# Will this change to a Trainium2 kernel pass its check?

The kernel runs 3 model parts in a row (internlm, longf, tinymoe) on the 8 cores of one Trainium2 chip. It is written with Tile and Bass and kept as a source tree under src/, which a build step joins into one file. The check builds it, runs it in the instruction-level simulator with the race detector on, and compares the outputs with a reference. The source before the change passes.

## The change

~~~diff
--- a/src/common/memory.py
+++ b/src/common/memory.py
@@ -4,7 +4,8 @@
 X_OWN = WEIGHTS2 + 23_040
 Y_ALL = X_OWN + 2560
 PARTS = Y_ALL + 8192
-BIASES = PARTS + 6144 + 1024
+FIRST = PARTS + 6144
+BIASES = FIRST + 4096
 WORK = BIASES + 1792
 WORK_END = END
 EARLY = C
--- a/src/internlm/attention.py
+++ b/src/internlm/attention.py
@@ -4,6 +4,7 @@
 from src.common.types import BF16, F32, P
 from src.internlm.config import HEAD, QUERIES, SCALE, TILES
 BANK_TILES = 4
+LATER = (0, TILES - 1)
 def score(k, plan, i, g):
     ring = k.pairs if i < BANK_TILES else k.wide
     out = ring.take("score", [P, i + 1, P], F32)
@@ -13,28 +14,29 @@
         k.nc.tensor.matmul(out[:, first:last, :], lhsT=query, rhs=keys[:, first:last, :], start=True, stop=last <= i)
     chain(k.nc, out[:, i, :], [(k.consts.ident[:], k.consts.upto[:])], start=False)
     return out
+def score_heads(k, plan, i):
+    plan.scores[i] = [score(k, plan, i, g)[:].rearrange("t j r -> t (j r)") for g in range(QUERIES)]
 def begin_weights(k, plan, i):
-    scores = [score(k, plan, i, g)[:].rearrange("t j r -> t (j r)") for g in range(QUERIES)]
     tiles = plan.weighted[i] = [plan.weights.take() for _ in range(QUERIES)]
     flat = [t[:].rearrange("t j r -> t (j r)")[:, : (i + 1) * P] for t in tiles]
     plan.scored[i] = flat, plan.small.take()[:]
-    exponents(k.nc, flat, scores, SCALE, plan.scored[i][1])
+    exponents(k.nc, flat, plan.scores[i], SCALE, plan.scored[i][1])
 def end_weights(k, plan, i):
     normalize(k.nc, *plan.scored[i])
 def weigh(k, plan, i):
+    score_heads(k, plan, i)
     begin_weights(k, plan, i)
     end_weights(k, plan, i)
-def flip_weights(k, plan, i):
+def flip_weights(k, plan, i, engines=("dve", "act")):
     count = i + 1
     turned = plan.weightsT.take()
-    turns = k.pairs if count == TILES else k.turns
-    for g, engine in enumerate(("dve", "act")):
-        bank = turns.take("turn", [P, count, P], BF16)
+    for g, engine in enumerate(engines):
+        bank = (k.flips if i in LATER else k.turns).take("turn", [P, count, P], BF16)
         flip(k.nc, bank, [plan.weighted[i][g][:, j, :] for j in range(count)], k.consts.ident)
         copy(k.nc, engine, turned[:, :count, g, :], bank[:])
     plan.weighted[i] = turned
 def mix_values(k, link, plan, i):
-    out = (k.sums if i == TILES - 1 else k.mixes).take("mix", [HEAD, QUERIES, P], F32)
+    out = (k.sums if i in LATER else k.mixes).take("mix", [HEAD, QUERIES, P], F32)
     chain(k.nc, out[:], [(plan.v[:, j, :], plan.weighted[i][:, j]) for j in range(i + 1)])
     mix = plan.mix.take()
     copy(k.nc, "act", mix[:], out[:])
--- a/src/internlm/loads.py
+++ b/src/internlm/loads.py
@@ -2,10 +2,10 @@
 from src.common.types import P
 from src.internlm.config import ANGLE_PARTS, CHUNKS, QUERIES, STEPS, TILES, WEIGHTS
 from src.internlm.tokens import far_columns, near_columns
-def projection_loads(k, plan, c):
+def projection_loads(k, plan, c, weights):
     size = STEPS // CHUNKS
-    for (name, _), tile in zip(WEIGHTS, plan.w[c]):
-        src = k.ins[f"internlm_{name}"][:, :].rearrange("(p s) n -> p s n", s=STEPS)
+    for w in weights:
+        tile, src = plan.w[c][w], k.ins[f"internlm_{WEIGHTS[w][0]}"][:, :].rearrange("(p s) n -> p s n", s=STEPS)
         yield Load(tile, tile[:], src[:, c * size : (c + 1) * size, :])
 def angle_loads(k, plan, part):
     rows = slice(ANGLE_PARTS[part][0] * P, (ANGLE_PARTS[part][-1] + 1) * P)
@@ -15,11 +15,13 @@
     x = [Load(plan.x[i], plan.x[i][:], k.ins["internlm_x"][i * P : (i + 1) * P, :]) for i in range(TILES)]
     yield Load(plan.gain_row, plan.gain_row[:], k.ins["internlm_g_a"][:].unsqueeze(0), "scalar")
     yield x[0]
-    yield from projection_loads(k, plan, 0)
+    yield from projection_loads(k, plan, 0, (1, 2))
     yield x[1]
+    yield from projection_loads(k, plan, 1, (1, 2))
     yield from angle_loads(k, plan, 0)
-    yield from projection_loads(k, plan, 1)
     yield x[2]
+    yield from projection_loads(k, plan, 0, (0,))
+    yield from projection_loads(k, plan, 1, (0,))
     yield from angle_loads(k, plan, 1)
     yield from x[3:]
 def output_loads(k, plan, core):
--- a/src/internlm/plan.py
+++ b/src/internlm/plan.py
@@ -1,5 +1,5 @@
 from src.common.arena import A, B, C, D, Ring
-from src.common.memory import GATHERED, WORK, WORK_END, X_OWN, Y_ALL
+from src.common.memory import FIRST, GATHERED, WORK, WORK_END, X_OWN, Y_ALL
 from src.common.types import BF16, CORES, F32, P
 from src.internlm.config import ANGLE_PARTS, CHUNKS, FAR_COLUMNS, HEAD, NEAR_COLUMNS, PACK, QUERIES, STEPS, TILES, TURNED, WEIGHTS, WIDTH
 class Plan:
@@ -7,13 +7,13 @@
         a = k.arena
         tiles = range(TILES)
         self.x = [a.sbuf("x", [P, WIDTH], BF16, C + 4096 * i, "load-attn1") for i in tiles]
-        size, at, self.w = STEPS // CHUNKS, C + 20_480, []
-        for c in range(CHUNKS):
-            self.w.append([])
-            for name, width in WEIGHTS:
-                self.w[c].append(a.sbuf(name, [P, size, width], BF16, at, "load-attn1"))
-                at += size * width * 2
+        s, self.w = k.area(C + 20_480, C + 36_864), [[None] * len(WEIGHTS) for _ in range(CHUNKS)]
+        for w in (1, 2, 0):
+            for c in range(CHUNKS):
+                name, width = WEIGHTS[w]
+                self.w[c][w] = s.take(name, [P, STEPS // CHUNKS, width], BF16, "load-attn1" if w else "load-attn2")
         self.xT = Ring(a, "xT", [P, STEPS, P], BF16, D, 2, "attn1")
+        self.first_xT = a.sbuf("first_xT", [P, STEPS, P], BF16, FIRST, "attn1-attn2")
         self.mix_all = [a.sbuf("mix_all", [P, CORES, QUERIES, P], BF16, GATHERED + 4096 * i, "load-proj1") for i in tiles]
         s = k.area(D + 28_672, D + 36_864)
         self.w_near = s.take("w_near", [P, CORES, QUERIES, NEAR_COLUMNS], BF16, "load-proj1")
@@ -37,6 +37,7 @@
         ]
         self.root = s.take("root", [P, TILES], F32, "load-attn1")
         self.mean_square = s.take("mean_square", [P, TILES], F32, "load-attn1")
+        self.squares = s.take("squares", [P, 2], F32, "load-attn1")
         self.raw = s.ring("raw", [P, TURNED, HEAD], BF16, 1, "attn1")
         self.qk = s.ring("qk", [P, TURNED, HEAD], BF16, 1, "attn1")
         self.part = s.ring("part", [P, 2, TURNED, HEAD], BF16, 1, "attn1")
@@ -46,7 +47,8 @@
         self.weightsT = s.ring("weightsT", [P, TILES, QUERIES, P], BF16, 1, "attn1")
         self.small = s.ring("small", [P, 4, QUERIES], F32, 4, "attn1")
         self.mix = s.ring("mix", [P, QUERIES, P], BF16, 3, "attn1")
-        self.scaled, self.flipped, self.projected, self.heads, self.scored, self.weighted = {}, {}, {}, {}, {}, {}
+        self.scaled, self.flipped, self.projected, self.raws, self.heads = {}, {}, {}, {}, {}
+        self.scores, self.scored, self.weighted = {}, {}, {}
     def angles_of(self, i):
         part = next(n for n, tiles in enumerate(ANGLE_PARTS) if i in tiles)
         return [t[:, i - ANGLE_PARTS[part][0], :] for t in self.angles[part]]
--- a/src/internlm/qkv.py
+++ b/src/internlm/qkv.py
@@ -1,37 +1,45 @@
 from src.common.evac import copy, scaled
 from src.common.pe import flip
 from src.common.types import ALU, BF16, F32, P
-from src.internlm.config import CHUNKS, HEAD, QKV, STEPS, TURNED
-def project(k, plan, i, steps):
-    if steps[0] == 0:
-        plan.projected[i] = k.heads.take("qkv", [P, QKV], F32)
-    out, xT, size = plan.projected[i], plan.flipped[i], STEPS // CHUNKS
-    for s in steps:
-        at = 0
-        for tile in plan.w[s // size]:
-            width = tile.shape[-1]
-            start, stop = (s, at) == (0, 0), s == STEPS - 1 and at + width == QKV
-            rhs = tile[:, s % size, :]
-            k.nc.tensor.matmul(out[:, at : at + width], lhsT=xT[:, s, :], rhs=rhs, start=start, stop=stop, skip_group_check=True)
-            at += width
-def turn_heads(k, plan, i):
-    nc = k.nc
-    root, qkv = plan.root[:, i : i + 1], plan.projected[i]
-    raw, part, qk = plan.raw.take(), plan.part.take(), plan.qk.take()
-    scaled(nc, "act", raw[:].rearrange("t h e -> t (h e)"), qkv[:, 0 : TURNED * HEAD], root)
-    scaled(nc, "act", plan.v[:, i, :], qkv[:, TURNED * HEAD :], root)
-    pairs, straight, crossed, out = (t.rearrange("t h (two e) -> t h two e", two=2) for t in (raw[:], part[:, 0], part[:, 1], qk[:]))
+from src.internlm.config import CHUNKS, HEAD, QKV, QUERIES, STEPS, TURNED, WEIGHTS
+QUERY, KEY = range(QUERIES), range(QUERIES, TURNED)
+SIZE = STEPS // CHUNKS
+def spot(weight):
+    at = sum(width for _, width in WEIGHTS[:weight])
+    return slice(at, at + WEIGHTS[weight][1])
+def open_bank(k, plan, i):
+    plan.projected[i] = k.heads.take("qkv", [P, QKV], F32)
+def project(k, plan, i, chunk, weights, start, stop):
+    out, xT = plan.projected[i], plan.flipped[i]
+    for n in range(SIZE):
+        for w in weights:
+            first, last = (n, w) == (0, weights[0]), (n, w) == (SIZE - 1, weights[-1])
+            rhs = plan.w[chunk][w][:, n, :]
+            lhsT = xT[:, chunk * SIZE + n, :]
+            k.nc.tensor.matmul(out[:, spot(w)], lhsT=lhsT, rhs=rhs, start=start and first, stop=stop and last, skip_group_check=True)
+def scale_heads(k, plan, i, heads=range(TURNED)):
+    some, root, qkv = slice(heads[0], heads[-1] + 1), plan.root[:, i : i + 1], plan.projected[i]
+    raw = plan.raws[i] = plan.raw.take()
+    wide = qkv[:, heads[0] * HEAD : (heads[-1] + 1) * HEAD]
+    scaled(k.nc, "act", raw[:, some].rearrange("t h e -> t (h e)"), wide, root)
+    if heads[-1] == KEY[0]:
+        scaled(k.nc, "act", plan.v[:, i, :], qkv[:, TURNED * HEAD :], root)
+def turn_heads(k, plan, i, heads=range(TURNED)):
+    nc, count, some = k.nc, len(heads), slice(heads[0], heads[-1] + 1)
+    raw, part, qk = plan.raws[i], plan.part.take(), plan.qk.take()
+    views = (raw[:, some], part[:, 0, some], part[:, 1, some], qk[:, some])
+    pairs, straight, crossed, out = (t.rearrange("t h (two e) -> t h two e", two=2) for t in views)
     cos, sin = plan.angles_of(i)
-    cos = cos.unsqueeze(1).unsqueeze(1).to_broadcast([P, TURNED, 2, HEAD // 2])
-    sin = sin.unsqueeze(1).to_broadcast([P, TURNED, HEAD // 2])
+    cos = cos.unsqueeze(1).unsqueeze(1).to_broadcast([P, count, 2, HEAD // 2])
+    sin = sin.unsqueeze(1).to_broadcast([P, count, HEAD // 2])
     nc.vector.tensor_tensor(straight, pairs, cos, ALU.mult)
     for half in range(2):
         nc.vector.tensor_tensor(crossed[:, :, half, :], pairs[:, :, 1 - half, :], sin, ALU.mult)
     for half, op in enumerate((ALU.subtract, ALU.add)):
         nc.vector.tensor_tensor(out[:, :, half, :], straight[:, :, half, :], crossed[:, :, half, :], op)
     plan.heads[i] = qk
-def flip_heads(k, plan, i):
-    bank = k.flips.take("flip", [P, TURNED, P], BF16)
-    flip(k.nc, bank, [plan.heads[i][:, h, :] for h in range(TURNED)], k.consts.ident)
-    copy(k.nc, "dve", plan.qkT[:, i], bank[:])
+def flip_heads(k, plan, i, heads=range(TURNED)):
+    bank = k.flips.take("flip", [P, len(heads), P], BF16)
+    flip(k.nc, bank, [plan.heads[i][:, h, :] for h in heads], k.consts.ident)
+    copy(k.nc, "dve", plan.qkT[:, i, heads[0] : heads[-1] + 1], bank[:])
 
--- a/src/internlm/tokens.py
+++ b/src/internlm/tokens.py
@@ -18,14 +18,21 @@
 def scale_tokens(k, plan, i):
     plan.scaled[i] = plan.xg.take()
     k.nc.vector.tensor_tensor(plan.scaled[i][:], plan.x[i][:], plan.gain[:], ALU.mult)
+def square_half(k, plan, i, half):
+    columns = slice(half * WIDTH // 2, (half + 1) * WIDTH // 2)
+    mean_square(k.nc, plan.squares[:, half : half + 1], plan.x[i][:, columns], WIDTH, plan.junk.take()[:, columns])
+def add_squares(k, plan, i, core):
+    k.nc.gpsimd.tensor_tensor(plan.mean_square[:, i : i + 1], plan.squares[:, 0:1], plan.squares[:, 1:2], ALU.add)
+    roots(k, plan, i, core)
 def statistics(k, plan, i, core):
-    one = slice(i, i + 1)
-    mean_square(k.nc, plan.mean_square[:, one], plan.x[i][:], WIDTH, plan.junk.take()[:])
-    inverse_root(k.nc, plan.root[:, one], plan.mean_square[:, one], EPS, k.consts.half[:])
+    mean_square(k.nc, plan.mean_square[:, i : i + 1], plan.x[i][:], WIDTH, plan.junk.take()[:])
+    roots(k, plan, i, core)
+def roots(k, plan, i, core):
+    inverse_root(k.nc, plan.root[:, i : i + 1], plan.mean_square[:, i : i + 1], EPS, k.consts.half[:])
     k.nc.gpsimd.tensor_copy(plan.x_near[:, i, :], plan.x[i][:, near_columns(core)])
     k.nc.gpsimd.tensor_copy(plan.x_far[:, i, :], plan.x[i][:, far_columns(core)])
 def flip_tokens(k, plan, i):
-    xT = plan.flipped[i] = plan.xT.take()
+    xT = plan.flipped[i] = plan.xT.take() if i else plan.first_xT
     blocks = plan.scaled[i][:].rearrange("t (p s) -> t s p", s=STEPS)
     for half, engine in enumerate(("dve", "act")):
         bank = k.flips.take("flip", [P, HALF, P], BF16)
--- a/src/longf/plan.py
+++ b/src/longf/plan.py
@@ -26,11 +26,11 @@
         s = k.area(WORK, WORK_END - 1760)
         self.mix = s.take("mix2", [P, TOKENS], BF16, "attn2-ffn2")
         self.mix_all = s.take("mix2_all", [P, CORES, OWN], BF16, "attn2-ffn2")
-        self.near_wide = s.ring("near_wide", [NEAR, WIDTH], BF16, 1, "crit2")
         self.scored, self.weighted, self.flipped = {}, {}, {}
     def _near(self, k):
         s = k.area(LATE, LATE + 24_576)
         self.xT = s.ring("x2T", [P, STEPS, P], BF16, 2, "attn2-crit2")
+        self.near_wide = s.ring("near_wide", [NEAR, WIDTH], BF16, 1, "crit2")
         self.near_mix = s.take("near_mix", [P, NEAR], BF16, "attn2-crit2")
         self.near_mix_all = s.take("near_mix_all", [P, CORES, NEAR], BF16, "attn2-crit2")
         self.near_mask = s.take("near_mask", [NEAR, NEAR_TILES * P], BF16, "attn2-crit2")
@@ -44,7 +44,7 @@
         self.near_owners = s.take("near_owners", [NEAR, NEAR_OWN], BF16, "attn2-out")
         self.norms = s.take("norms", [P, 2, HALF], BF16, "attn2-ffn2")
         self.params = s.take("params", [P, 2 * STEPS + 1, 8], F32, "attn2-ffn2")
-        s = k.area(WORK_END - 1760, WORK_END)
+        s = k.area(WORK_END - 1760, WORK_END - 160)
         self.scratch = s.ring("scratch2", [P, 24], F32, 2, "crit2-ffn2")
     def _own(self, k):
         s = k.area(X_OWN, Y_ALL)
--- a/src/schedule.py
+++ b/src/schedule.py
@@ -9,7 +9,6 @@
 from src.internlm import output as output1
 from src.internlm import qkv as qkv1
 from src.internlm import tokens as tokens1
-from src.internlm.config import STEPS as STEPS1
 from src.internlm.config import TILES as TILES1
 from src.internlm.plan import Plan as Plan1
 from src.longf import attention as attention2
@@ -25,8 +24,7 @@
 from src.tinymoe import tokens as tokens3
 from src.tinymoe.pipeline import Pipeline
 from src.tinymoe.plan import Plan as Plan3
-QUARTER = STEPS1 // 4
-LATER_SENDS = 13
+LATER_SENDS = 14
 class Schedule:
     def __init__(self, k):
         self.k = k
@@ -46,22 +44,41 @@
     def begin(self):
         self.load(loads1.first_loads(self.k, self.one))
         self.core, self.pool_core = self.k.nc.sync.partition_id(), self.k.nc.gpsimd.partition_id()
-        self.connect([t[:] for t in self.one.mix_all[:-1] + [self.one.y_near[i] for i in (1, 2, 3)]], 2 * TILES1 - 3, spare=LATER_SENDS)
+        self.connect([t[:] for t in self.one.mix_all[1:-1] + [self.one.y_near[i] for i in (1, 2, 3)]], 2 * TILES1 - 4, spare=LATER_SENDS)
     def internlm(self):
         k, p = self.k, self.one
+        def kv(i, c):
+            if c == 0:
+                qkv1.open_bank(k, p, i)
+            qkv1.project(k, p, i, c, (1, 2), c == 0, (i, c) == (0, 1))
+        def q(i, c):
+            if (i, c) == (0, 0):
+                qkv1.open_bank(k, p, i)
+            qkv1.project(k, p, i, c, (0,), (i, c) == (0, 0), c == 1)
         return {
             "load_w_o": lambda: self.load(loads1.output_loads(k, p, self.pool_core)),
             "stats": lambda i: tokens1.statistics(k, p, i, self.pool_core),
+            "square": lambda i, half: tokens1.square_half(k, p, i, half),
+            "add_squares": lambda i: tokens1.add_squares(k, p, i, self.pool_core),
             "flip": lambda i: tokens1.flip_tokens(k, p, i),
             "spread_gain": lambda: tokens1.spread_gain(k, p),
             "scale": lambda i: tokens1.scale_tokens(k, p, i),
-            "project": lambda i, q: qkv1.project(k, p, i, range(q * QUARTER, (q + 1) * QUARTER)),
+            "kv": kv,
+            "q": q,
+            "raise_heads": lambda i: qkv1.scale_heads(k, p, i),
+            "raise_key": lambda: qkv1.scale_heads(k, p, 0, qkv1.KEY),
+            "raise_query": lambda: qkv1.scale_heads(k, p, 0, qkv1.QUERY),
             "turn": lambda i: qkv1.turn_heads(k, p, i),
+            "turn_key": lambda: qkv1.turn_heads(k, p, 0, qkv1.KEY),
+            "turn_query": lambda: qkv1.turn_heads(k, p, 0, qkv1.QUERY),
+            "flip_key": lambda: qkv1.flip_heads(k, p, 0, qkv1.KEY),
+            "flip_query": lambda: qkv1.flip_heads(k, p, 0, qkv1.QUERY),
             "flip_heads": lambda i: qkv1.flip_heads(k, p, i),
             "weigh": lambda i: attention1.weigh(k, p, i),
             "begin_weights": lambda i: attention1.begin_weights(k, p, i),
             "end_weights": lambda i: attention1.end_weights(k, p, i),
-            "flip_weights": lambda i: attention1.flip_weights(k, p, i),
+            "flip_weights": lambda i, *engines: attention1.flip_weights(k, p, i, engines or ("dve", "act")),
+            "score": lambda i: attention1.score_heads(k, p, i),
             "mix": lambda i: attention1.mix_values(k, self.link, p, i),
             "near_out": lambda i: output1.project_near(k, self.link, p, i),
             "far_out": lambda i: output1.project_far(k, p, i),
@@ -75,8 +92,8 @@
             arrivals = (p.near_mix_all, p.near_parts, p.near_out_rows, self.one.mix_all[-1], self.one.y_near[4])
             self.connect([t[:] for t in arrivals], 5, "near")
         def last_links():
-            arrivals = (p.mix_all, p.midT_all, *p.parts, self.three.parts, self.three.y_all)
-            self.connect([*(t[:] for t in arrivals), self.one.far[:, :, :]], 8, "last")
+            arrivals = (p.mix_all, p.midT_all, *p.parts, self.three.parts, self.three.y_all, self.one.mix_all[0])
+            self.connect([*(t[:] for t in arrivals), self.one.far[:, :, :]], 9, "last")
         group = attention2.near_group()
         tile = attention2.tile_group
         near_steps = (
--- a/src/score.py
+++ b/src/score.py
@@ -10,8 +10,19 @@
 spread_gain = step("spread_gain")
 scale = step("scale")
 load_w_o = step("load_w_o")
-project = step("project")
+kv = step("kv")
+q = step("q")
+raise_heads = step("raise_heads")
+raise_key = step("raise_key")
+raise_query = step("raise_query")
 turn = step("turn")
+turn_key = step("turn_key")
+turn_query = step("turn_query")
+flip_key = step("flip_key")
+flip_query = step("flip_query")
+score = step("score")
+square = step("square")
+add_squares = step("add_squares")
 flip_heads = step("flip_heads")
 weigh = step("weigh")
 flip_weights = step("flip_weights")
@@ -63,14 +74,13 @@
 load_lower = step("load_lower")
 INTERNLM = (
     spread_gain(), wake(20), scale(0), flip(0), stats(0), load_biases(), load_rows(),
-    project(0, 0), project(0, 1), scale(1), flip(1), stats(1), scale(2), project(0, 2), project(0, 3), turn(0), load_w_o(), stats(2),
-    load_heads(), project(1, 0), project(1, 1), flip(2), project(1, 2), scale(3), flip_heads(0), weigh(0), project(1, 3),
-    turn(1), stats(3),
-    project(2, 0), project(2, 1), flip_heads(1), flip_weights(0), flip(3), weigh(1), mix(0), project(2, 2), scale(4),
-    project(2, 3), turn(2), stats(4), late_consts(),
-    project(3, 0), flip_heads(2), flip_weights(1), project(3, 1), mix(1), weigh(2), flip(4), project(3, 2), project(3, 3),
-    turn(3), flip_weights(2), project(4, 0), flip_heads(3), mix(2), weigh(3), project(4, 1), project(4, 2), project(4, 3),
-    flip_weights(3), turn(4), mix(3), near_out(1), flip_heads(4), begin_weights(4), near_out(2), end_weights(4), near_out(3),
+    kv(0, 0), scale(1), flip(1), stats(1), kv(0, 1), raise_key(), turn_key(), scale(2), load_w_o(), load_heads(),
+    kv(1, 0), kv(1, 1), flip_key(), flip(2), stats(2), q(1, 0), q(1, 1), scale(3), raise_heads(1), turn(1), kv(2, 0),
+    flip(3), stats(3), kv(2, 1), flip_heads(1), q(2, 0), score(1), begin_weights(1), q(2, 1), raise_heads(2), end_weights(1), turn(2),
+    kv(3, 0), late_consts(), kv(3, 1), flip_weights(1), scale(4), q(3, 0), flip_heads(2), mix(1), q(3, 1), raise_heads(3),
+    score(2), begin_weights(2), turn(3), square(4, 0), flip(4), flip_heads(3), end_weights(2), score(3), flip_weights(2, "act", "act"),
+    begin_weights(3), kv(4, 0), mix(2), kv(4, 1), end_weights(3), flip_weights(3), square(4, 1), add_squares(4), q(4, 0), mix(3), q(4, 1),
+    raise_heads(4), turn(4), near_out(1), flip_heads(4), score(4), begin_weights(4), near_out(2), end_weights(4), near_out(3),
 )
 CROSSING = (
     links(0), near_consts(), flip2(0), project2(0), flip2(1), flip_heads2(0), project2(1), flip2(2), mark(1),
@@ -78,20 +88,20 @@
 )
 LONGF = (
     near_attend(0), mix(4), near_attend(1), near(0), warm(2), near_attend(2), near_attend(3),
-    flip_rows(), weigh2(0), mark(2), load_small(), load_lift(0, 1, after=2), load_lift(1, after=2), near_out(4),
+    flip_rows(), weigh2(0), mark(2), load_small(), load_lift(0, 1, after=2), load_lift(1, after=2), q(0, 0), q(0, 1), raise_query(), near_out(4),
     near(1), far_out(3), near(2), far_out(2), near(3), near(4), near(5), near(6),
-    weigh2(1), flip2(3), project2(3),
-    merge_gains(), near(7), near(8), mark_sent(3), load_lower(0, after=3), load_lift(2), flip_heads2(3), far_out(4), far_out(0), near_out(0),
-    load_own(),
+    turn_query(), weigh2(1), flip2(3), project2(3),
+    merge_gains(), near(7), near(8), mark_sent(3), load_lower(0, after=3), load_lift(2), flip_heads2(3), far_out(4), flip_query(), load_own(),
+    score(0), begin_weights(0),
 )
 TINYMOE = (
-    flip3(), keep3(), far_out(1), links(1), flip_weights2(0), mix2(0), weigh2(2), flip_weights2(1), lift(0, 0), mix2(1), lift(0, 1),
-    flip_weights2(2),
-    weigh2(3), mix2(2), lift(0, 2), lift(0, 3), flip_weights2(3), mix2(3), own(0), load_lower(1), load_lift(3),
-    load_lower(2), lift(1, 0), scales(), send_far(), lift(1, 1), lift(1, 2), factors(), gate(0), lift(1, 3), gate(1),
-    spread_norm(0), spread_norm(1), lower(0), lift(2, 0), lift(2, 1), own(1), lift(2, 2), lift(2, 3), own(2), mark_sent(6),
-    load_lift(4, after=6), load_lower(3), load_lower(4), gate(2), lower(1), expert(3), own_lift(0), own_lift(1), own_lift(2),
+    flip3(), keep3(), far_out(1), end_weights(0), links(1), flip_weights2(0), mix2(0), weigh2(2), flip_weights2(1), lift(0, 0), mix2(1),
+    lift(0, 1), flip_weights2(2), weigh2(3), mix2(2), flip_weights(0), lift(0, 2), lift(0, 3), flip_weights2(3), mix2(3), own(0), mix(0),
+    load_lower(1), load_lift(3),
+    load_lower(2), lift(1, 0), scales(), lift(1, 1), lift(1, 2), factors(), gate(0), lift(1, 3), gate(1),
+    spread_norm(0), spread_norm(1), far_out(0), near_out(0), send_far(), lower(0), lift(2, 0), lift(2, 1), own(1), lift(2, 2), lift(2, 3), own(2),
+    mark_sent(6), load_lift(4, after=6), load_lower(3), load_lower(4), gate(2), lower(1), expert(3), own_lift(0), own_lift(1), own_lift(2),
     own_lower(0), own_lower(1), own(3), own_lower(2), own_lower(3), own(4),
-    store_near(1, 2, 3, 4), store_far(), expert(4), own(5), lower(4), finish(0), own(6), finish(1), finish(2),
+    store_near(1, 2, 3, 4), store_far(), expert(4), lower(4), finish(0), own(5), own(6), finish(1), finish(2),
 )
 
--- a/src/tinymoe/plan.py
+++ b/src/tinymoe/plan.py
@@ -19,9 +19,9 @@
             self.up.append(a.sbuf("up", [P, STEPS, HIDDEN], BF16, lift + MATRIX, lift_life))
             self.down.append(a.sbuf("down", [P, HIDDEN_STEPS, WIDTH], BF16, lower, lower_life))
         s = k.area(WORK + 2048, WORK_END - 1760)
+        self.hT = s.take("hT", [P, STEPS, TOKENS], BF16, "moe-moe2")
         self.gated = s.ring("gated", [P, HIDDEN_STEPS, TOKENS], F32, 2, "moe-moe2")
         self.lifted = s.ring("lifted", [P, HIDDEN_STEPS, TOKENS], F32, 2, "moe-moe2")
-        self.hT = s.take("hT", [P, STEPS, TOKENS], BF16, "moe-moe2")
         self.root = s.take("root3", [P, TOKENS], F32, "moe-moe2")
         self.factor = s.take("factor", [P, EXPERTS, TOKENS], F32, "moe-moe2")
         source = SOURCE_WIDTH // P
@@ -33,10 +33,11 @@
         self.yT = d.take("yT", [P, source, TOKENS], BF16, "moe-moe2")
         self.squares = d.take("squares", [P, source, TOKENS], BF16, "moe")
         self.hidden = k.area(D, D + 1536).ring("hidden3", [P, HIDDEN_STEPS, TOKENS], BF16, 2, "moe-moe2")
+        s = k.area(WORK_END - 160, WORK_END)
         self.gain_raw = s.take("gain3", [P, STEPS // 2, 2], BF16, "attn2-moe2")
         self.merged = s.take("merged", [P, 2, STEPS], F32, "attn2-moe2")
         self.gates = s.take("gates", [TOKENS, EXPERTS], BF16, "attn2-moe2")
-        s = k.area(GATHERED, GATHERED + 10_240)
+        s = k.area(GATHERED + 4096, GATHERED + 12_288)
         self.parts = s.take("parts3", [TOKENS, WIDTH], BF16, "ffn2-out")
         self.y_all = s.take("y3_all", [TOKENS, WIDTH], BF16, "ffn2-out")
         self.part = a.sbuf("part3", [TOKENS, WIDTH], BF16, C, "moe2-out")
~~~

## Review

The diff moves weights, banks and links in src/; no line of the tree has been printed yet. This look opens src/common/memory.py to learn which offsets surround PARTS, the new FIRST region and BIASES.

~~~text
$ cat -n src/common/memory.py | sed -n '1,60p'
1	from src.common.arena import C, D, END
2	from src.common.program import CONSTANTS_END
3	WEIGHTS2 = CONSTANTS_END
4	X_OWN = WEIGHTS2 + 23_040
5	Y_ALL = X_OWN + 2560
6	PARTS = Y_ALL + 8192
7	BIASES = PARTS + 6144 + 1024
8	WORK = BIASES + 1792
9	WORK_END = END
10	EARLY = C
11	LATE = C + 12_288
12	GATHERED = D + 8192
~~~

The lines show BIASES moving from PARTS + 7168 to PARTS + 10240, so WORK starts 3072 bytes later while WORK_END stays END. This look asks how src/common/arena.py defines C, D and END, the lifetimes, and what the area, Ring and overlap rules enforce.

~~~text
$ cat -n src/common/arena.py | sed -n '1,80p'
1	from math import prod
2	from src.common.types import BYTES
3	SLOT = 36_864
4	A, B, C, D = (n * SLOT for n in range(4))
5	SMALL = 4 * SLOT
6	END = 212_800
7	BANK = 2048
8	PHASES = ("load", "attn1", "proj1", "attn2", "crit2", "ffn2", "moe", "moe2", "out")
9	def size_of(shape, dtype):
10	    return -(-prod(shape[1:]) * BYTES[dtype] // 32) * 32
11	class Arena:
12	    def __init__(self, tc, stack):
13	        self.pool = stack.enter_context(tc.sbuf_pool(name="arena", bufs=1))
14	        self.banks = stack.enter_context(tc.psum_pool(name="banks", bufs=1))
15	        self.spots = []
16	        self.count = 0
17	    def fresh(self, name):
18	        self.count += 1
19	        return f"{name}_{self.count}"
20	    def claim(self, name, at, size, life):
21	        first, last = (PHASES.index(x) for x in (life.split("-") * 2)[:2])
22	        assert at % 32 == 0 and at + size <= END, (name, at, size)
23	        for other, lo, hi, since, until in self.spots:
24	            clash = at < hi and lo < at + size and first <= until and since <= last
25	            assert not clash, f"{name} and {other} share bytes"
26	        self.spots.append((name, at, at + size, first, last))
27	    def put(self, name, shape, dtype, at):
28	        label = self.fresh(name)
29	        return self.pool.tile(list(shape), dtype, name=label, tag=label, offset=at)
30	    def sbuf(self, name, shape, dtype, at, life):
31	        self.claim(name, at, size_of(shape, dtype), life)
32	        return self.put(name, shape, dtype, at)
33	    def psum(self, name, shape, dtype, bank):
34	        assert bank + -(-prod(shape[1:]) * BYTES[dtype] // BANK) <= 8, name
35	        label = self.fresh(name)
36	        return self.banks.tile(list(shape), dtype, name=label, tag=label, offset=bank * BANK)
37	class Area:
38	    def __init__(self, arena, start, end):
39	        self.arena, self.at, self.end = arena, start, end
40	    def _room(self, name, shape, dtype, count=1):
41	        at = self.at
42	        self.at += size_of(shape, dtype) * count
43	        assert self.at <= self.end, f"{name} ends at {self.at}, past {self.end}"
44	        return at
45	    def take(self, name, shape, dtype, life):
46	        return self.arena.sbuf(name, shape, dtype, self._room(name, shape, dtype), life)
47	    def ring(self, name, shape, dtype, count, life):
48	        return Ring(self.arena, name, shape, dtype, self._room(name, shape, dtype, count), count, life)
49	class Banks:
50	    def __init__(self, arena, banks, width=1):
51	        self.arena, self.places, self.turn = arena, banks[::width], 0
52	    def take(self, name, shape, dtype):
53	        bank = self.places[self.turn % len(self.places)]
54	        self.turn += 1
55	        return self.arena.psum(name, shape, dtype, bank)
56	class Ring:
57	    def __init__(self, arena, name, shape, dtype, at, count, life):
58	        self.arena, self.name, self.shape, self.dtype, self.at, self.count, self.turn = arena, name, list(shape), dtype, at, count, 0
59	        self.size = size_of(shape, dtype)
60	        arena.claim(name, at, self.size * count, life)
61	    def take(self):
62	        at = self.at + self.size * (self.turn % self.count)
63	        self.turn += 1
64	        return self.arena.put(self.name, self.shape, self.dtype, at)
~~~

The arena lines show that C is 73728, D is 110592, SMALL is 147456, END is 212800, and that claims clash only when declared phases overlap, so declared lifetimes may differ from use. This look asks what src/internlm/plan.py claims, where and for which phases.

~~~text
$ cat -n src/internlm/plan.py | sed -n '1,62p'
1	from src.common.arena import A, B, C, D, Ring
2	from src.common.memory import GATHERED, WORK, WORK_END, X_OWN, Y_ALL
3	from src.common.types import BF16, CORES, F32, P
4	from src.internlm.config import ANGLE_PARTS, CHUNKS, FAR_COLUMNS, HEAD, NEAR_COLUMNS, PACK, QUERIES, STEPS, TILES, TURNED, WEIGHTS, WIDTH
5	class Plan:
6	    def __init__(self, k):
7	        a = k.arena
8	        tiles = range(TILES)
9	        self.x = [a.sbuf("x", [P, WIDTH], BF16, C + 4096 * i, "load-attn1") for i in tiles]
10	        size, at, self.w = STEPS // CHUNKS, C + 20_480, []
11	        for c in range(CHUNKS):
12	            self.w.append([])
13	            for name, width in WEIGHTS:
14	                self.w[c].append(a.sbuf(name, [P, size, width], BF16, at, "load-attn1"))
15	                at += size * width * 2
16	        self.xT = Ring(a, "xT", [P, STEPS, P], BF16, D, 2, "attn1")
17	        self.mix_all = [a.sbuf("mix_all", [P, CORES, QUERIES, P], BF16, GATHERED + 4096 * i, "load-proj1") for i in tiles]
18	        s = k.area(D + 28_672, D + 36_864)
19	        self.w_near = s.take("w_near", [P, CORES, QUERIES, NEAR_COLUMNS], BF16, "load-proj1")
20	        self.w_far = s.take("w_far", [P, CORES, QUERIES, FAR_COLUMNS], BF16, "load-proj1")
21	        self.y = Ring(a, "y", [P, NEAR_COLUMNS], BF16, B + 24_576, 3, "proj1-attn2")
22	        s = k.area(X_OWN, Y_ALL)
23	        self.x_near = s.take("x_near", [P, TILES, NEAR_COLUMNS], BF16, "load-proj1")
24	        self.x_far = s.take("x_far", [P, TILES, FAR_COLUMNS], BF16, "load-proj1")
25	        self.y_near = {
26	            i: a.sbuf("y_near", [P, CORES, NEAR_COLUMNS], BF16, Y_ALL + 1536 * (i - 1), "load-attn2") for i in tiles if i
27	        }
28	        self.y_far = a.sbuf("y_far", [P, PACK], BF16, Y_ALL + 6144, "load-attn2")
29	        self.far = k.nc.dram_tensor("far", [CORES, P, PACK], BF16)
30	        self.junk = Ring(a, "junk", [P, WIDTH], BF16, A + 24_576, 1, "load-attn1")
31	        self.xg = Ring(a, "xg", [P, WIDTH], BF16, A + 28_672, 2, "load-attn1")
32	        self.gain = a.sbuf("gain", [P, WIDTH], BF16, B + 25_600, "load-attn1")
33	        self.gain_row = a.sbuf("gain_row", [1, WIDTH], BF16, B + 29_696, "load")
34	        s = k.area(WORK, WORK_END)
35	        self.angles = [
36	            [s.take(name, [P, len(part), HEAD // 2], BF16, "load-attn1") for name in ("cos", "sin")] for part in ANGLE_PARTS
37	        ]
38	        self.root = s.take("root", [P, TILES], F32, "load-attn1")
39	        self.mean_square = s.take("mean_square", [P, TILES], F32, "load-attn1")
40	        self.raw = s.ring("raw", [P, TURNED, HEAD], BF16, 1, "attn1")
41	        self.qk = s.ring("qk", [P, TURNED, HEAD], BF16, 1, "attn1")
42	        self.part = s.ring("part", [P, 2, TURNED, HEAD], BF16, 1, "attn1")
43	        self.qkT = s.take("qkT", [P, TILES, TURNED, P], BF16, "attn1")
44	        self.v = s.take("v", [P, TILES, HEAD], BF16, "attn1")
45	        self.weights = s.ring("weights", [P, TILES, P], BF16, 2, "attn1")
46	        self.weightsT = s.ring("weightsT", [P, TILES, QUERIES, P], BF16, 1, "attn1")
47	        self.small = s.ring("small", [P, 4, QUERIES], F32, 4, "attn1")
48	        self.mix = s.ring("mix", [P, QUERIES, P], BF16, 3, "attn1")
49	        self.scaled, self.flipped, self.projected, self.heads, self.scored, self.weighted = {}, {}, {}, {}, {}, {}
50	    def angles_of(self, i):
51	        part = next(n for n, tiles in enumerate(ANGLE_PARTS) if i in tiles)
52	        return [t[:, i - ANGLE_PARTS[part][0], :] for t in self.angles[part]]
~~~

The plan shows qkT, v, cos, sin, root and rings in the WORK area, declared for phases that end with attn1, while the changed order turns tile 0's query and scores it in LONGF and mixes it in TINYMOE: sharing with later tiles is the first hazard. Which sizes does src/internlm/config.py give?

~~~text
$ grep -rnE '^[A-Z_, ]+ ?=' src
src/tinymoe/tokens.py:7:SOURCE_STEPS = SOURCE_WIDTH // P
src/tinymoe/tokens.py:8:ORDER = [n + at for n in range(SOURCE_STEPS) for at in range(0, STEPS, SOURCE_STEPS)]
src/tinymoe/config.py:1:TOKENS = 96
src/tinymoe/config.py:2:WIDTH = 1536
src/tinymoe/config.py:3:SOURCE_WIDTH = 768
src/tinymoe/config.py:4:EXPERTS = 5
src/tinymoe/config.py:5:HIDDEN = 512
src/tinymoe/config.py:6:STEPS = WIDTH // 128
src/tinymoe/config.py:7:HIDDEN_STEPS = HIDDEN // 128
src/tinymoe/config.py:8:OWN = TOKENS // 8
src/tinymoe/config.py:9:BANK_COLUMNS = 512
src/tinymoe/config.py:10:EPS = 1e-6
src/tinymoe/plan.py:5:MATRIX = 12_288
src/tinymoe/plan.py:6:PLACES = (
src/tinymoe/loads.py:3:PIECES = 2
src/tinymoe/pipeline.py:4:WIDE = [P, HIDDEN_STEPS, TOKENS]
src/main.py:3:EIGHT = ("core_a", "core_b", "hbm")
src/score.py:64:INTERNLM = (
src/score.py:75:CROSSING = (
src/score.py:79:LONGF = (
src/score.py:87:TINYMOE = (
src/schedule.py:28:QUARTER = STEPS1 // 4
src/schedule.py:29:LATER_SENDS = 13
src/internlm/tokens.py:7:HALF = STEPS // 2
src/internlm/config.py:1:TOKENS = 640
src/internlm/config.py:2:WIDTH = 2048
src/internlm/config.py:3:TILES = TOKENS // 128
src/internlm/config.py:4:EPS = 1e-6
src/internlm/config.py:5:SCALE = 0.088388348
src/internlm/config.py:6:HEAD = 128
src/internlm/config.py:7:QUERIES = 2
src/internlm/config.py:8:STEPS = WIDTH // 128
src/internlm/config.py:9:TURNED = QUERIES + 1
src/internlm/config.py:10:QKV = (QUERIES + 2) * HEAD
src/internlm/config.py:11:WEIGHTS = (("w_q", QUERIES * HEAD), ("w_k", HEAD), ("w_v", HEAD))
src/internlm/config.py:12:CHUNKS = 2
src/internlm/config.py:13:ANGLE_PARTS = (range(1), range(1, TILES))
src/internlm/config.py:14:READ = 768
src/internlm/config.py:15:NEAR_COLUMNS = READ // 8
src/internlm/config.py:16:FAR_COLUMNS = (WIDTH - READ) // 8
(105 lines in all)
~~~

This look asks what src/longf/plan.py places in WORK, LATE, EARLY and PARTS, and for which phases.

~~~text
$ cat -n src/longf/plan.py | sed -n '1,80p'
1	from src.common.arena import D
2	from src.common.memory import BIASES, EARLY, GATHERED, LATE, PARTS, WEIGHTS2, WORK, WORK_END, X_OWN, Y_ALL
3	from src.common.types import BF16, CORES, F32, P
4	from src.longf.config import HALF, HEADS, HIDDEN_STEPS, NEAR, NEAR_OWN, NEAR_TILES, OWN, QKV, ROWS, STEPS, TILES, TOKENS, WIDTH
5	class Plan:
6	    def __init__(self, k):
7	        a = k.arena
8	        s = k.area(WEIGHTS2, X_OWN)
9	        self.w_qkv = s.take("w2_qkv", [P, STEPS, QKV], BF16, "load-attn2")
10	        self.w_o = s.take("w2_o", [P, STEPS, WIDTH], BF16, "load-ffn2")
11	        self.w_up = s.take("w2_up", [P, STEPS, HIDDEN_STEPS * P], BF16, "load-ffn2")
12	        self.w_down = s.take("w2_down", [P, HIDDEN_STEPS, WIDTH], BF16, "load-ffn2")
13	        s = k.area(BIASES, WORK)
14	        self.rows = s.take("rows", [ROWS, WIDTH], BF16, "load-ffn2")
15	        self.b_up = s.take("b_up", [HIDDEN_STEPS, P], BF16, "load-ffn2")
16	        self._attention(k)
17	        self._near(k)
18	        self._own(k)
19	    def _attention(self, k):
20	        s = k.area(EARLY, LATE)
21	        self.weights = s.ring("weights2", [P, 3, P], BF16, 4, "attn2-crit2")
22	        self.weightsT = s.ring("weights2T", [P, 3, P], BF16, 4, "attn2-crit2")
23	        self.small = s.ring("small2", [P, 4, HEADS], F32, 4, "attn2-crit2")
24	        self.qkv = s.take("qkv2", [P, TILES, QKV], BF16, "attn2-crit2")
25	        self.qkT = s.take("qk2T", [P, 2, TOKENS], BF16, "attn2-crit2")
26	        s = k.area(WORK, WORK_END - 1760)
27	        self.mix = s.take("mix2", [P, TOKENS], BF16, "attn2-ffn2")
28	        self.mix_all = s.take("mix2_all", [P, CORES, OWN], BF16, "attn2-ffn2")
29	        self.near_wide = s.ring("near_wide", [NEAR, WIDTH], BF16, 1, "crit2")
30	        self.scored, self.weighted, self.flipped = {}, {}, {}
31	    def _near(self, k):
32	        s = k.area(LATE, LATE + 24_576)
33	        self.xT = s.ring("x2T", [P, STEPS, P], BF16, 2, "attn2-crit2")
34	        self.near_mix = s.take("near_mix", [P, NEAR], BF16, "attn2-crit2")
35	        self.near_mix_all = s.take("near_mix_all", [P, CORES, NEAR], BF16, "attn2-crit2")
36	        self.near_mask = s.take("near_mask", [NEAR, NEAR_TILES * P], BF16, "attn2-crit2")
37	        self.picks = [s.take("pick", [P, NEAR], BF16, "attn2-crit2") for _ in range(2)]
38	        self.near_hidden = s.take("near_hidden", [P, HIDDEN_STEPS, NEAR], BF16, "crit2")
39	        self.near_midT = s.take("near_midT", [P, STEPS, NEAR], BF16, "crit2")
40	        self.near_parts = s.take("near_parts", [NEAR, WIDTH], BF16, "attn2-crit2")
41	        self.near_rows = s.take("near_rows", [NEAR_OWN, WIDTH], BF16, "crit2")
42	        self.near_out_rows = s.take("near_out_rows", [NEAR, WIDTH], BF16, "attn2-crit2")
43	        s = k.area(D + 1536, D + 3520)
44	        self.near_owners = s.take("near_owners", [NEAR, NEAR_OWN], BF16, "attn2-out")
45	        self.norms = s.take("norms", [P, 2, HALF], BF16, "attn2-ffn2")
46	        self.params = s.take("params", [P, 2 * STEPS + 1, 8], F32, "attn2-ffn2")
47	        s = k.area(WORK_END - 1760, WORK_END)
48	        self.scratch = s.ring("scratch2", [P, 24], F32, 2, "crit2-ffn2")
49	    def _own(self, k):
50	        s = k.area(X_OWN, Y_ALL)
51	        self.midT = s.take("mid2T", [P, STEPS, OWN], BF16, "ffn2")
52	        s = k.area(WEIGHTS2, WEIGHTS2 + 4608)
53	        self.hidden = s.take("hidden2", [P, HIDDEN_STEPS, TOKENS], BF16, "ffn2-out")
54	        self.wide = s.take("wide2", [P, HALF], BF16, "ffn2-out")
55	        self.y = s.take("y2", [P, HALF], BF16, "ffn2-out")
56	        s = k.area(WEIGHTS2 + 4608, WEIGHTS2 + 13_824)
57	        self.part = s.take("part2", [P, TILES, WIDTH], BF16, "moe")
58	        s = k.area(GATHERED + 12_288, GATHERED + 20_480)
59	        self.midT_all = s.take("mid2T_all", [P, CORES, STEPS, OWN], BF16, "attn2-ffn2")
60	        self.x_own = s.take("x2_own", [P, HALF], BF16, "attn2-ffn2")
61	        s = k.area(PARTS, BIASES)
62	        self.parts = [s.take("parts2", [P, TILES // 2, WIDTH], BF16, "ffn2") for _ in range(TILES // 2)]
~~~

The diff moves hT first in WORK + 2048 and gain3, merged, gates to WORK_END - 160. This look asks what src/tinymoe/plan.py places, where, and for which phases.

~~~text
$ cat -n src/tinymoe/plan.py | sed -n '1,60p'
1	from src.common.arena import A, B, C, D
2	from src.common.memory import GATHERED, WORK, WORK_END
3	from src.common.types import BF16, F32, P
4	from src.tinymoe.config import EXPERTS, HIDDEN, HIDDEN_STEPS, SOURCE_WIDTH, STEPS, TOKENS, WIDTH
5	MATRIX = 12_288
6	PLACES = (
7	    (A, "attn1-moe", A + 2 * MATRIX, "attn2-moe"),
8	    (B, "load-moe", B + 2 * MATRIX, "crit2-moe"),
9	    (C + MATRIX, "ffn2-moe", C, "moe"),
10	    (A, "moe2", A + 2 * MATRIX, "moe2"),
11	    (B, "moe2", B + 2 * MATRIX, "moe2"),
12	)
13	class Plan:
14	    def __init__(self, k):
15	        a = k.arena
16	        self.gate, self.up, self.down = [], [], []
17	        for lift, lift_life, lower, lower_life in PLACES:
18	            self.gate.append(a.sbuf("gate", [P, STEPS, HIDDEN], BF16, lift, lift_life))
19	            self.up.append(a.sbuf("up", [P, STEPS, HIDDEN], BF16, lift + MATRIX, lift_life))
20	            self.down.append(a.sbuf("down", [P, HIDDEN_STEPS, WIDTH], BF16, lower, lower_life))
21	        s = k.area(WORK + 2048, WORK_END - 1760)
22	        self.gated = s.ring("gated", [P, HIDDEN_STEPS, TOKENS], F32, 2, "moe-moe2")
23	        self.lifted = s.ring("lifted", [P, HIDDEN_STEPS, TOKENS], F32, 2, "moe-moe2")
24	        self.hT = s.take("hT", [P, STEPS, TOKENS], BF16, "moe-moe2")
25	        self.root = s.take("root3", [P, TOKENS], F32, "moe-moe2")
26	        self.factor = s.take("factor", [P, EXPERTS, TOKENS], F32, "moe-moe2")
27	        source = SOURCE_WIDTH // P
28	        d = k.area(D + 3520, GATHERED)
29	        self.scale = d.take("scale3", [TOKENS, 1], F32, "moe")
30	        self.high = d.take("high", [TOKENS, 1], BF16, "moe")
31	        self.low = d.take("low", [TOKENS, 1], F32, "moe")
32	        self.scales = d.take("scales", [TOKENS, 2, TOKENS], BF16, "moe")
33	        self.yT = d.take("yT", [P, source, TOKENS], BF16, "moe-moe2")
34	        self.squares = d.take("squares", [P, source, TOKENS], BF16, "moe")
35	        self.hidden = k.area(D, D + 1536).ring("hidden3", [P, HIDDEN_STEPS, TOKENS], BF16, 2, "moe-moe2")
36	        self.gain_raw = s.take("gain3", [P, STEPS // 2, 2], BF16, "attn2-moe2")
37	        self.merged = s.take("merged", [P, 2, STEPS], F32, "attn2-moe2")
38	        self.gates = s.take("gates", [TOKENS, EXPERTS], BF16, "attn2-moe2")
39	        s = k.area(GATHERED, GATHERED + 10_240)
40	        self.parts = s.take("parts3", [TOKENS, WIDTH], BF16, "ffn2-out")
41	        self.y_all = s.take("y3_all", [TOKENS, WIDTH], BF16, "ffn2-out")
42	        self.part = a.sbuf("part3", [TOKENS, WIDTH], BF16, C, "moe2-out")
~~~

Hazards named: WORK bytes of qkT, v and rings against mix2 and hT; w_q at C + 28672 and above against the area at LATE; first_xT at FIRST; parts3 at GATHERED + 4096 against mix_all[0]; link counts. Which sizes does src/longf/config.py give?

~~~text
$ cat -n src/longf/config.py | sed -n '1,40p'
1	TOKENS = 512
2	WIDTH = 768
3	TILES = TOKENS // 128
4	HEAD = 64
5	HEADS = 2
6	WORKERS = 6
7	STEPS = WIDTH // 128
8	QKV = 3 * HEADS * HEAD
9	HIDDEN = 3072
10	HIDDEN_STEPS = HIDDEN // 8 // 128
11	OWN = TOKENS // 8
12	ROWS_A_TILE = OWN // TILES
13	HALF = WIDTH // 2
14	SCALE = 0.125
15	EPS = 1e-5
16	WINDOW = 128
17	FIRST_TILE = 1
18	NEAR = 96
19	NEAR_TILES = 3
20	NEAR_OWN = NEAR // 8
21	NORMS = ("g_a", "b_a", "g_m", "b_m")
22	ROW_QKV, ROW_O, ROW_DOWN, ROW_NORMS = 0, 1, 2, 3
23	ROWS = ROW_NORMS + len(NORMS)
~~~

The printed offsets put first_xT, BIASES, w_q at C + 28672, and hT to factor at WORK + 2048 to 12800 without a claim clash; v at WORK + 8288 meets lifted at 7424. The middle of src/schedule.py, lines 99 to 175, was not yet printed; it holds own, mark_sent, load_lift and finish. This look asks what each step there calls.

~~~text
$ cat -n src/schedule.py | sed -n '99,178p'
99	        own_steps = (
100	            lambda: attention2.scatter_own(self.link, p),
101	            lambda: own.project(k, p),
102	            lambda: own.gather_mid(k, self.link, p),
103	            lambda: own.scatter_parts(self.link, p, 0),
104	            lambda: own.scatter_parts(self.link, p, 1),
105	            lambda: own.finish(k, p),
106	            lambda: own.send(self.link, p),
107	        )
108	        return {
109	            "mark": lambda n: k.marks.pass_by(k.nc.tensor, n),
110	            "mark_sent": lambda n: k.marks.pass_by(k.nc.gpsimd, n),
111	            "hold_sends": lambda n: k.marks.hold_sends(n),
112	            "late_consts": lambda: k.consts.late(),
113	            "wake": lambda n: keep_warm(k.nc, k.flips.take("warm", [P, P], F32)[:], k.consts.ident[:], n),
114	            "warm": lambda n, bank=0: keep_warm(k.nc, k.arena.psum("warm", [P, 512], F32, bank)[:], p.w_o[:, 0, 0:512], 2 * n),
115	            "near_consts": lambda: near.constants(k, p),
116	            "flip_rows": lambda: params2.flip_rows(k, p),
117	            "spread_norm": lambda n: own.spread_norm(k, p, n),
118	            "flip2": lambda j: tokens2.flip_tokens(k, p, self.one, j),
119	            "project2": lambda j: qkv2.project(k, p, j),
120	            "flip_heads2": lambda j: qkv2.flip_heads(k, p, j),
121	            "links": lambda n: (near_links, last_links)[n](),
122	            "load_heads": lambda: self.load(loads2.head_loads(k, p, self.pool_core)),
123	            "load_biases": lambda: self.load(loads2.bias_loads(k, p, self.core)),
124	            "load_rows": lambda: self.load(loads2.row_loads(k, p)),
125	            "load_own": lambda: loads2.load_own_rows(k, p, self.one),
126	            "weigh2": lambda j: attention2.weigh(k, p, tile(j)),
127	            "flip_weights2": lambda j: attention2.flip_weights(k, p, tile(j)),
128	            "mix2": lambda j: attention2.mix_values(k, p, tile(j), attention2.owned(p, j)),
129	            "near_attend": lambda n: near_attention[n](),
130	            "near": lambda n: near_steps[n](),
131	            "own": lambda n: own_steps[n](),
132	            "own_lift": lambda f: own.lift(k, p, f),
133	            "own_lower": lambda j: [own.lower(k, p, j, h) for h in range(2)],
134	        }
135	    def tinymoe(self):
136	        k, p = self.k, self.three
137	        sums, hidden = {}, {}
138	        def lift(x, *quarters):
139	            for quarter in quarters or range(4):
140	                experts3.lift(k, p, x, quarter, sums.setdefault(x, []))
141	        def gate(x):
142	            hidden[x] = experts3.gate(k, p, x, sums[x])
143	        pipeline = Pipeline(k.tc)
144	        def step(x):
145	            hidden[x] = pipeline.step(k, p, x, hidden[x - 1], self.sums)
146	        def lower(x):
147	            if x == 0:
148	                self.sums = experts3.output_banks(k)
149	            experts3.lower(k, p, x, hidden[x], self.sums)
150	        last_steps = (
151	            lambda: (output3.partial(k, p, self.sums), output3.scatter(self.link, p)),
152	            lambda: output3.finish(k, self.link, p, self.two.near_owners[:]),
153	            lambda: self.link.collect(
154	                [self.two.landed, p.landed],
155	                lambda: (own.store_output(k, self.two), output3.store(k, p)),
156	                ENGINE.SP,
157	                ENGINE.Activation,
158	            ),
159	        )
160	        return {
161	            "load_small": lambda: self.load(loads3.small_loads(k, p)),
162	            "load_lift": lambda x, *which: self.load(loads3.lift_loads(k, p, x, which or (0, 1))),
163	            "load_lower": lambda x: self.load(loads3.lower_loads(k, p, x)),
164	            "merge_gains": lambda: tokens3.merge_gains(k, p, self.two),
165	            "flip3": lambda: tokens3.flip_tokens(k, p, self.two),
166	            "keep3": lambda: tokens3.keep_tokens(k, p, self.two),
167	            "scales": lambda: tokens3.scales(k, p),
168	            "factors": lambda: tokens3.factors(k, p),
169	            "lift": lift,
170	            "gate": gate,
171	            "lower": lower,
172	            "expert": step,
173	            "finish": lambda n: last_steps[n](),
174	        }
175	def run(tc, ins, outs, stack):
176	    with tc.manual_schedule():
177	        s = Schedule(Program(tc, ins, outs, stack))
178	        s.begin()
~~~

Plans allocate overlapping tiles up front, so this look asks which docs lines say how Tile treats a pool tile placed by offset over another tile that is live.

~~~text
$ grep -rnE overlap docs
(library or docs, not printed)
~~~

The docs grep pointed to docs/trainium-docs/programming-models/02-tile.md line 48, on tiles with offsets that overlap. This look reads lines 44 to 70 there: when does the first write of an overlapping tile wait, and for whom?

~~~text
$ cat -n docs/trainium-docs/programming-models/02-tile.md | sed -n '44,70p'
(library or docs, not printed)
~~~

Line 48 of that page states, for pool tiles placed with offset=, that the first write to a tile is held until every tile written before it on those bytes has been used for the last time. This look asks where gated and lifted are written in src/tinymoe/experts.py.

~~~text
$ cat -n src/tinymoe/experts.py | sed -n '1,60p'
1	from src.common.pe import chain
2	from src.common.types import ALU, F32, FN, P
3	from src.tinymoe.config import BANK_COLUMNS, EXPERTS, HIDDEN_STEPS, SOURCE_WIDTH, STEPS, TOKENS, WIDTH
4	from src.tinymoe.tokens import ORDER
5	def lift_banks(k, count=2):
6	    return [k.lifts.take("lift", [P, HIDDEN_STEPS, TOKENS], F32) for _ in range(count)]
7	def lift_matrix(k, plan, w, bank, steps):
8	    for f in steps:
9	        last = chain(k.nc, bank[:, f, :], [(w[:, s, f * P : (f + 1) * P], plan.hT[:, s, :]) for s in ORDER])
10	    return last
11	def lift(k, plan, x, quarter, sums):
12	    which, half = divmod(quarter, 2)
13	    if half == 0:
14	        sums += lift_banks(k, 1)
15	    lift_matrix(k, plan, (plan.gate, plan.up)[which][x], sums[which], (2 * half, 2 * half + 1))
16	def gate(k, plan, x, sums):
17	    nc = k.nc
18	    gated, lifted, hidden = plan.gated.take(), plan.lifted.take(), plan.hidden.take()
19	    wide = [P, HIDDEN_STEPS, TOKENS]
20	    nc.vector.tensor_tensor(gated[:], sums[0][:], plan.root[:].unsqueeze(1).to_broadcast(wide), ALU.mult)
21	    nc.scalar.activation(gated[:], gated[:], FN.Silu)
22	    nc.vector.tensor_tensor(lifted[:], sums[1][:], plan.factor[:, x, :].unsqueeze(1).to_broadcast(wide), ALU.mult)
23	    nc.vector.tensor_tensor(hidden[:], gated[:], lifted[:], ALU.mult)
24	    return hidden
25	def lower(k, plan, x, hidden, sums):
26	    if x == EXPERTS - 1:
27	        for c, bank in enumerate(sums):
28	            residual(k, plan, c, bank)
29	    for c, bank in enumerate(sums):
30	        for f in range(HIDDEN_STEPS):
31	            columns = plan.down[x][:, f, c * BANK_COLUMNS : (c + 1) * BANK_COLUMNS]
32	            first, last = (x, f) == (0, 0), (x, f) == (EXPERTS - 1, HIDDEN_STEPS - 1)
33	            end = k.nc.tensor.matmul(bank[:], lhsT=hidden[:, f, :], rhs=columns, start=first, stop=last, skip_group_check=True)
34	    return end
35	def residual(k, plan, c, bank):
36	    for at in range(0, BANK_COLUMNS, 2 * P):
37	        s = (c * BANK_COLUMNS + at) // (2 * P) % (SOURCE_WIDTH // (2 * P))
38	        for b in range(2):
39	            out = bank[:, at + b : at + 2 * P : 2]
40	            k.nc.tensor.matmul(out, lhsT=plan.yT[:, 2 * s + b, :], rhs=k.consts.eighth[:], start=False, stop=False, skip_group_check=True)
41	def output_banks(k):
42	    return [k.arena.psum("down3", [TOKENS, BANK_COLUMNS], F32, bank) for bank in (1, 6, 7)][: WIDTH // BANK_COLUMNS]
~~~

This look asks which step of src/tinymoe/tokens.py writes hT, root3, factor and merged, and which of them precede the last read of tile 0.

~~~text
$ cat -n src/tinymoe/tokens.py | sed -n '1,60p'
1	from src.common.norms import scale_and_shift
2	from src.common.pe import chain, flip
3	from src.common.types import ALU, BF16, F32, FN, P
4	from src.longf.config import NORMS, ROW_NORMS
5	from src.longf.params import norm_of, pair_columns
6	from src.tinymoe.config import EPS, EXPERTS, SOURCE_WIDTH, STEPS, TOKENS
7	SOURCE_STEPS = SOURCE_WIDTH // P
8	ORDER = [n + at for n in range(SOURCE_STEPS) for at in range(0, STEPS, SOURCE_STEPS)]
9	def merge_gains(k, plan, before):
10	    for which in range(2):
11	        row = ROW_NORMS + NORMS.index(("g_m", "b_m")[which])
12	        source = before.params[:, SOURCE_STEPS : 2 * SOURCE_STEPS, row]
13	        for at in range(0, STEPS, SOURCE_STEPS):
14	            gain = plan.gain_raw[:].rearrange("p s b -> p (s b)")[:, at : at + SOURCE_STEPS]
15	            k.nc.vector.tensor_tensor(plan.merged[:, which, at : at + SOURCE_STEPS], source, gain, ALU.mult)
16	def flip_tokens(k, plan, before):
17	    plan.banks = []
18	    for b in range(2):
19	        bank = k.flips.take("flip", [P, SOURCE_STEPS // 2, TOKENS], BF16)
20	        flip(k.nc, bank, [before.near_out_rows[:, pair_columns(n)] for n in range(b, SOURCE_STEPS, 2)], k.consts.ident)
21	        plan.banks.append(bank)
22	    for n in ORDER:
23	        gain, bias = (plan.merged[:, which, n : n + 1] for which in range(2))
24	        scale_and_shift(k.nc, ("dve", "act")[n % 2], plan.hT[:, n, :], plan.banks[n % 2][:, n % SOURCE_STEPS // 2, :], gain, bias)
25	def keep_tokens(k, plan, before):
26	    for n in range(SOURCE_STEPS):
27	        gain, bias = norm_of(before, "m", n, pairs=True)
28	        scale_and_shift(k.nc, ("dve", "act")[n % 2], plan.yT[:, n, :], plan.banks[n % 2][:, n // 2, :], gain, bias)
29	def scales(k, plan):
30	    nc = k.nc
31	    nc.scalar.activation(plan.squares[:], plan.yT[:], FN.Square)
32	    total = k.sums.take("squares", [TOKENS, 1], F32)
33	    chain(nc, total[:], [(plan.squares[:, n, :], k.consts.one[:]) for n in range(SOURCE_STEPS)])
34	    nc.vector.tensor_scalar(plan.scale[:], total[:], scalar1=1.0 / SOURCE_WIDTH, scalar2=EPS, op0=ALU.mult, op1=ALU.add)
35	    nc.gpsimd.tensor_tensor(plan.scale[:], plan.scale[:], k.consts.half[:TOKENS, :], ALU.pow)
36	    nc.vector.tensor_copy(plan.high[:], plan.scale[:])
37	    nc.vector.tensor_tensor(plan.low[:], plan.scale[:], plan.high[:], ALU.subtract)
38	    for n, part in enumerate((plan.high, plan.low)):
39	        nc.vector.tensor_scalar_mul(plan.scales[:, n, :], k.consts.ident[:TOKENS, :TOKENS], part[:])
40	def factors(k, plan):
41	    nc = k.nc
42	    both = [plan.scales[:, n, :] for n in range(2)]
43	    root = k.sums.take("root", [P, TOKENS], F32)
44	    chain(nc, root[:], [(k.consts.one[:TOKENS, :].to_broadcast([TOKENS, P]), scale) for scale in both])
45	    nc.vector.tensor_copy(plan.root[:], root[:])
46	    factor = k.sums.take("factor", [P, EXPERTS, TOKENS], F32)
47	    for x in range(EXPERTS):
48	        chain(nc, factor[:, x, :], [(plan.gates[:, x : x + 1].to_broadcast([TOKENS, P]), scale) for scale in both])
49	    nc.vector.tensor_copy(plan.factor[:], factor[:])
~~~

factors and gate write root3, factor, gated and lifted after mix(0), and hT is written after flip_query. Open, unread: the library's collective code and load_own_rows. What does the check say of the changed kernel?

## Verdict

1. The change delays tile 0's query, scores and mix, reorders steps and moves memory; arena claims and Tile's waits for a tile's last use guard shared bytes.
2. In WORK, tile 0 keeps qkT at 4448 to 8288, v to 9568, weights to 12128 and weightsT to 14688. hT (2048 to 4352) is written in flip3 after turn_query and flip_query; lifted, root3 and factor are written in factors and gate, after mix(0). mix2_all follows raise_query through links(1). Closed.
3. near_out_rows ends at C + 26112, below w_q at C + 28672; load_lift(2) stands after q(0, 1). first_xT ends at BIASES. Closed.
4. parts3 and y3_all moved to GATHERED + 4096, off mix_all[0]; far_out(1) precedes links(1). Closed.
5. Sends are 6, 5 and 9; 5 + 9 is the spare 14, and 6 + 14 equals the former 7 + 13. The reuse of semaphores inside collective was not read: open, likely harmless.
6. load_own_rows stays unread. The weightiest risk, late tile 0 bytes, comes out ordered: likely passes.

Forecast: passes.

## The check

~~~text
tile_stack_internlm_longf_tinymoe.py: 40 modules, 1568 lines
Relative error of output 0 in the simulator: 3.709e-03
Relative error of output 1 in the simulator: 6.801e-03
Relative error of output 2 in the simulator: 7.680e-03
1 passed
~~~

## What the pass rests on

The check passed, with relative errors of 3.7e-03, 6.8e-03 and 7.7e-03. Tile 0's transposed tokens now live outside the ring of two xT slots until q(0, 1) in LONGF. Which docs lines say how a slot reused before an old tile's last use ends?

~~~text
$ grep -rnE '[Dd]eadlock|last use|tile slot' docs/trainium-docs/programming-models/02-tile.md
(library or docs, not printed)
~~~

This look opens src/internlm/tokens.py to see the exact line that picks first_xT, and which engines flip_tokens uses to write the transposed tokens before kv reads them.

~~~text
$ cat -n src/internlm/tokens.py | sed -n '30,45p'
30	def roots(k, plan, i, core):
31	    inverse_root(k.nc, plan.root[:, i : i + 1], plan.mean_square[:, i : i + 1], EPS, k.consts.half[:])
32	    k.nc.gpsimd.tensor_copy(plan.x_near[:, i, :], plan.x[i][:, near_columns(core)])
33	    k.nc.gpsimd.tensor_copy(plan.x_far[:, i, :], plan.x[i][:, far_columns(core)])
34	def flip_tokens(k, plan, i):
35	    xT = plan.flipped[i] = plan.xT.take() if i else plan.first_xT
36	    blocks = plan.scaled[i][:].rearrange("t (p s) -> t s p", s=STEPS)
37	    for half, engine in enumerate(("dve", "act")):
38	        bank = k.flips.take("flip", [P, HALF, P], BF16)
39	        flip(k.nc, bank, [blocks[:, half * HALF + s, :] for s in range(HALF)], k.consts.ident)
40	        copy(k.nc, engine, xT[:, half * HALF : (half + 1) * HALF, :], bank[:])
~~~

The page says at line 48, for tiles placed with offset=, that a first write waits for the last use of the tiles written earlier on those bytes, and at line 206, on manual_schedule regions, that the build is refused as a deadlock where the slot awaited by one instruction becomes free only through another that is written after it for its own engine; src/internlm/tokens.py line 35 picks first_xT. Does the kernel still build when tile 0 uses the ring?

src/internlm/tokens.py line 35 keeps the transposed tokens of tile 0 in first_xT, outside the two-slot ring xT, because q(0, 0) and q(0, 1) read them only in LONGF. Without it, tile 0 and tile 2 share slot 0. The copies of flip(2), on dve and act, wait for the last matmul of q(0, 1) on the PE, while kv(2, 0) and kv(2, 1), earlier on the PE, wait for the dve copy and the act copy in turn. That is a cycle, so Tile's scheduler should refuse the kernel as a deadlock.

~~~diff
--- a/src/internlm/tokens.py
+++ b/src/internlm/tokens.py
@@ -32,7 +32,7 @@
     k.nc.gpsimd.tensor_copy(plan.x_near[:, i, :], plan.x[i][:, near_columns(core)])
     k.nc.gpsimd.tensor_copy(plan.x_far[:, i, :], plan.x[i][:, far_columns(core)])
 def flip_tokens(k, plan, i):
-    xT = plan.flipped[i] = plan.xT.take() if i else plan.first_xT
+    xT = plan.flipped[i] = plan.xT.take()
     blocks = plan.scaled[i][:].rearrange("t (p s) -> t s p", s=STEPS)
     for half, engine in enumerate(("dve", "act")):
         bank = k.flips.take("flip", [P, HALF, P], BF16)
~~~

The build should stop in Tile's scheduler with a deadlock message that speaks of a tile slot or release, likely naming an xT tile and the copies of flip(2); no run on the 8 cores should start.

~~~text
tile_stack_internlm_longf_tinymoe.py: 40 modules, 1568 lines
E   concourse.bass_interp.DeadlockException: Deadlock detected!
E   Tile xT_129_515 (needed by I-525, InstTensorCopy from src/common/evac.py:6) is waiting for a slot of tag 'xT_129' (without tag= or offset=, a tile's tag is its name) of pool 'arena' (bufs=1); live tiles on the bytes of that tag's free slots: xT_113_325.
E   If tiles on the same bytes must be live at the same time, give one of them other bytes, for example with offset= or a larger ring window.
Core 0 deadlocked waiting for tile slot xT_129_515 (space=SB, bytes=524288, tag=Some("xT_129_arena_97")) in I-525
Core 0 deadlocked waiting for tile slot xT_129_515 (space=SB, bytes=524288, tag=Some("xT_129_arena_97")) in I-535
(cores stuck: [0]; every core's waits and its program are in check.log)
1 failed
~~~

## Why

The changed src/score.py places q(0, 0) and q(0, 1), which read tile 0's transposed tokens, in LONGF, after flip(2), kv(2, 0) and kv(2, 1). In src/internlm/tokens.py, flip_tokens keeps these tokens in first_xT, outside the two-slot ring xT. With tile 0 put back into the ring, tiles 0 and 2 share a slot, and Tile's scheduler refused the build: a copy waited for the slot of xT_129_515 while xT_113_325, likely tile 0's, was live on its bytes. That run bears out the separate buffer; the runs do not isolate the moves in WORK, the shift of parts3 and y3_all, or the send counts. In these versions, the xT ring held where a tile's last projection stood before the flip that reused its slot, and failed where tile 0's query projection stood after it.

Read before the verdict: src/common/memory.py:1-60, src/common/arena.py:1-80, src/internlm/plan.py:1-62, src/longf/plan.py:1-80, src/tinymoe/plan.py:1-60, src/longf/config.py:1-40, src/schedule.py:99-178, docs/trainium-docs/programming-models/02-tile.md:44-70, src/tinymoe/experts.py:1-60, src/tinymoe/tokens.py:1-60.
